# Will this change to a Trainium2 kernel pass its check?

The kernel runs 3 model parts in a row (qformer, siglip, santa) on the 8 cores of one Trainium2 chip. It is written with Tile and Bass and kept as a source tree under src/, which a build step joins into one file. The check builds it, runs it in the instruction-level simulator with the race detector on, and compares the outputs with a reference. The source before the change passes.

## The change

~~~diff
--- a/src/common/matmul.py
+++ b/src/common/matmul.py
@@ -9,12 +9,11 @@
             s.wait("pe", each[i])
         ins = s.kit.pe.matmul(out, lhs_t, rhs, start=start and i == 0, stop=stop and i == last)
     return s.mark("pe", ins)
-def flips(s, moves, after=()):
+def flips(s, moves, after=(), base=0):
     s.wait("pe", *after)
-    eye = s.kit.consts.eye
     for out, in_ in moves:
-        rows = in_.shape[0]
-        ins = s.kit.pe.transpose(out, in_, eye[:rows, :rows])
+        rows = slice(base, base + in_.shape[0])
+        ins = s.kit.pe.transpose(out, in_, s.kit.consts.eye[rows, rows])
     return s.mark("pe", ins)
 def spread(s, out, row, n, start=True):
     return s.op("pe", (), s.kit.pe.matmul, out, row, s.kit.consts.ones[:, :n], start=start, stop=False)
--- a/src/qformer/layer.py
+++ b/src/qformer/layer.py
@@ -40,16 +40,19 @@
 def source_keys(kit, plan, wires, stream):
     with section(kit, "source_keys") as s:
         started = close.residual(s, plan, FIRST, plan.b_o, rows=plan.x)
-        a, b = source.keys(s, plan, (2, 7))
+        a = source.keys(s, plan, 2)
+        b, v_2, third = source.third_head(s, plan, 7, 3, source.pair_weights(s, plan))
         s.op("pool", (), kit.pool.tensor_copy, plan.norm_a[:, :, :], plan.norm_a16[:, :, :])
         gate = s.gate(a)
         s.keep([a], plan.ck_a)
         s.keep([b], plan.ck_b)
         s.banks([a], 2)
-        s.banks([b], 7)
-        s.keep([started], plan.x, plan.b_o, kit.consts.eye, kit.consts.ones)
+        s.banks([b, v_2], 7)
+        s.keep([third], plan.cv)
+        s.banks([third], 3)
+        s.keep([started], plan.x, plan.b_o, kit.consts.ones)
         s.banks([started], *FIRST)
-        s.rest(plan.memT, plan.w_ck, plan.b_ck, plan.norm_a, plan.norm_a16)
+        s.rest(plan.memT, plan.w_ck, plan.w_cv, plan.w_2, plan.v_2, plan.b_ck, plan.norm_a, plan.norm_a16, kit.consts.eye)
     stream.batch("w_v of siglip", gate)
     wires.swap("keys", source.key_swap(plan))
 def first_close(kit, plan, wires):
--- a/src/qformer/loads.py
+++ b/src/qformer/loads.py
@@ -13,8 +13,8 @@
     yield from (load(by_blocks, name) for name in ("w_k", "w_q", "w_v"))
     yield "mem", plan.mem, [(plan.mem[:, i, :], mem[i * 128 : (i + 1) * 128, :]) for i in range(4)]
     yield load(by_blocks, "w_ck")
+    yield load(by_blocks, "w_cv")
     yield "w_o", plan.w_o, mix_rows(plan.w_o, ins["qformer_w_o"])
-    yield load(by_blocks, "w_cv")
     yield load(by_blocks, "w_cq")
     yield "w_co", plan.w_co, mix_rows(plan.w_co, ins["qformer_w_co"])
     yield load(by_blocks, "w_up")
--- a/src/qformer/plan.py
+++ b/src/qformer/plan.py
@@ -29,7 +29,8 @@
         wide = {"cp": bf(128, c.HEADS, c.SOURCE), "cpT": bf(128, c.HEADS * 8, c.HALF)}
         self.cp, self.cpT = lay("act", wide, at=3 * c.DIM * 2).values()
         self.mem = kit.place("mem", "a0", 0, [128, 4, c.SOURCE_DIM])
-        self.memT = kit.place("memT", "a1", 0, [128, c.SOURCE_TILES, c.OWN])
+        after = {"memT": bf(128, c.SOURCE_TILES, c.OWN), "w_2": bf(128, c.SOURCE_TILES, 128), "v_2": bf(128, c.OWN)}
+        self.memT, self.w_2, self.v_2 = lay("a1", after).values()
         self.w_ck, self.w_cv, self.w_o, self.w_co = lay(
             "a2",
             {
--- a/src/qformer/source.py
+++ b/src/qformer/source.py
@@ -1,7 +1,7 @@
 from src.common.matmul import add_col, chain, copy, flips
 from src.qformer import config as c
 K = c.SOURCE_TILES
-LOW = slice(0, 64)
+LOW, HIGH = slice(0, 64), slice(64, 128)
 def turn(s, plan, m, bank, engine, after=()):
     spots = s.kit.bf16(bank).rearrange("p (k n) -> p k n", k=8)
     flipped = flips(s, [(spots[:, k, :], plan.mem[:, m, k::K]) for k in range(8)], after)
@@ -11,23 +11,30 @@
     moves = [(spots[:, k, i * 128 : (i + 1) * 128], plan.mem[:, m + i, 8 + k :: K]) for i in range(2) for k in range(3)]
     flipped = flips(s, moves, after)
     return lambda: copy(s, engine, plan.memT[:, 8:11, m * 128 : (m + 2) * 128], spots, [flipped])
-def keys(s, plan, banks):
-    kit, marks = s.kit, []
-    for bank, rows, cols, dst, bias, engine in (
-        (banks[0], slice(0, 128), slice(0, 128), plan.ck_a, plan.b_ck[:, 0:1], "dve"),
-        (banks[1], LOW, slice(128, 192), plan.ck_b, plan.b_ck[LOW, 1:2], "act"),
-    ):
-        out = kit.f32(bank)[rows, :]
-        done = chain(s, out, [(plan.w_ck[:, t, cols], plan.memT[:, t, :]) for t in range(K)])
-        marks.append(add_col(s, engine, dst[:, 0, :], out, bias, [done]))
-    return marks
+def pair_weights(s, plan):
+    pool = s.kit.pool
+    s.op("pool", (), pool.tensor_copy, plan.w_2[:, :, 0:64], plan.w_ck[:, :, 128:192])
+    return s.op("pool", (), pool.tensor_copy, plan.w_2[:, :, 64:128], plan.w_cv[:, :, 128:192])
+def keys(s, plan, bank):
+    out = s.kit.f32(bank)
+    done = chain(s, out, [(plan.w_ck[:, t, 0:128], plan.memT[:, t, :]) for t in range(K)])
+    return add_col(s, "dve", plan.ck_a[:, 0, :], out, plan.b_ck[:, 0:1], [done])
+def third_head(s, plan, bank, turn_bank, paired):
+    out = s.kit.f32(bank)
+    done = chain(s, out, [(plan.w_2[:, t, :], plan.memT[:, t, :]) for t in range(K)], [paired])
+    k_out = add_col(s, "act", plan.ck_b[:, 0, :], out[LOW, :], plan.b_ck[LOW, 1:2], [done])
+    v_out = copy(s, "dve", plan.v_2[HIGH, :], out[HIGH, :], [done])
+    spots = s.kit.bf16(turn_bank)[:, 0:256].rearrange("p (m n) -> p m n", m=4)
+    moves = [(spots[:, m, :], plan.v_2[HIGH, m * 128 : (m + 1) * 128]) for m in range(4)]
+    flipped = flips(s, moves, [v_out], base=64)
+    return k_out, v_out, copy(s, "dve", plan.cv[:, 0:4, 128:192], spots, [flipped])
 def values(s, plan, m, bank, engine):
     out = s.kit.f32(bank)
     for i in range(2):
         at = slice((m + i) * 128, (m + i + 1) * 128)
-        done = chain(s, out[:, i * 192 : (i + 1) * 192], [(plan.memT[:, t, at], plan.w_cv[:, t, :]) for t in range(K)])
-    rows = plan.cv[:, m : m + 2, :].rearrange("p i n -> p (i n)")
-    return lambda: copy(s, engine, rows, out[:, 0:384], [done])
+        done = chain(s, out[:, i * 128 : (i + 1) * 128], [(plan.memT[:, t, at], plan.w_cv[:, t, 0:128]) for t in range(K)])
+    spots = out[:, 0:256].rearrange("p (i n) -> p i n", i=2)
+    return lambda: copy(s, engine, plan.cv[:, m : m + 2, 0:128], spots, [done])
 def key_swap(plan):
     return [(plan.ck_a[:, 1, :], plan.ck_a[:, 0, :]), (plan.ck_b[:, 1, :], plan.ck_b[:, 0, :])]
 def value_swap(plan):
~~~

## Review

The diff moves a source head's values into source_keys in src/qformer/layer.py, where its keys were computed already, adds tiles w_2 and v_2 and reorders the w_cv load. This read takes lines 1-80 of that file: which sections run before and after source_keys, which banks they use, and where memT, cv and w_cv are next read or written?

~~~text
$ cat -n src/qformer/layer.py | sed -n '1,80p'
1	from src.common.exchange import gather, scatter
2	from src.common.matmul import preload, warm
3	from src.common.order import section
4	from src.qformer import close, cross, fold, mlp, selfattn, source
5	from src.siglip import config as after
6	ROWS = "R p n -> S p R n"
7	FIRST = (6, 1)
8	def self_attention(kit, plan, wires):
9	    consts = kit.consts
10	    with section(kit, "self_attention") as s:
11	        selfattn.biases(s, plan)
12	        warm(s, 5, 7)
13	        turned = selfattn.turn(s, plan)
14	        scores, v_0, v_1 = selfattn.project(s, plan, turned)
15	        evacs = [source.turn(s, plan, 0, 2, "act")]
16	        exps, v_1 = selfattn.soften(s, plan, scores, v_1)
17	        def fill(h):
18	            if h == 0:
19	                evacs.append(source.turn_rest(s, plan, 0, 3, "dve"))
20	            if h == 2:
21	                evacs.append(source.turn(s, plan, 1, 7, "dve"))
22	        marks, _, mixed = selfattn.mix(s, plan, exps, (v_0, v_1), fill)
23	        out = [evac() for evac in evacs]
24	        later = [
25	            source.turn(s, plan, 2, 4, "act"),
26	            source.turn(s, plan, 3, 0, "dve"),
27	            source.turn_rest(s, plan, 2, 5, "act"),
28	        ]
29	        out += [evac() for evac in later]
30	        for mark, bank in zip(out, (2, 3, 7, 4, 0, 5)):
31	            s.banks([mark], bank)
32	        s.keep([mixed[0]], plan.mix1_a)
33	        s.keep([mixed[1]], plan.mix1_b)
34	        s.banks([mixed[0]], 6)
35	        s.banks([mixed[1]], 1)
36	        s.keep([marks[2]], plan.xs, plan.x, plan.xqT, plan.xsT, plan.w_q, plan.w_k, plan.w_v, plan.q_a, plan.q_b, plan.k_a, plan.k_b)
37	        s.keep([marks[2]], plan.v, plan.p, plan.pT, plan.b_q, plan.b_k, plan.b_v)
38	        s.rest(plan.mem, plan.memT, *plan.soft.tensors, consts.eye, consts.ones, consts.zeros)
39	    wires.post("mix1", [gather(plan.all1_a[:, :, :], plan.mix1_a[:, :], ROWS), gather(plan.all1_b[:, :, :], plan.mix1_b[:, :], ROWS)])
40	def source_keys(kit, plan, wires, stream):
41	    with section(kit, "source_keys") as s:
42	        started = close.residual(s, plan, FIRST, plan.b_o, rows=plan.x)
43	        a, b = source.keys(s, plan, (2, 7))
44	        s.op("pool", (), kit.pool.tensor_copy, plan.norm_a[:, :, :], plan.norm_a16[:, :, :])
45	        gate = s.gate(a)
46	        s.keep([a], plan.ck_a)
47	        s.keep([b], plan.ck_b)
48	        s.banks([a], 2)
49	        s.banks([b], 7)
50	        s.keep([started], plan.x, plan.b_o, kit.consts.eye, kit.consts.ones)
51	        s.banks([started], *FIRST)
52	        s.rest(plan.memT, plan.w_ck, plan.b_ck, plan.norm_a, plan.norm_a16)
53	    stream.batch("w_v of siglip", gate)
54	    wires.swap("keys", source.key_swap(plan))
55	def first_close(kit, plan, wires):
56	    with section(kit, "first_pick") as s:
57	        picked = close.pick(s, plan, plan.all1_a, plan.all1_b)
58	        s.keep(picked, plan.mixT)
59	        s.rest(plan.all1_a, plan.all1_b)
60	    with section(kit, "first_close") as s:
61	        projected = close.project(s, plan, FIRST, plan.mixT, plan.w_o)
62	        evacs = []
63	        def fill():
64	            evacs.extend(source.values(s, plan, m, bank, engine) for m, bank, engine in ((0, 4, "act"), (2, 5, "dve")))
65	        normed = close.norm(s, plan, FIRST, (0, 3), projected, plan.x1T, plan.norm_a, fill)
66	        out = [evac() for evac in evacs]
67	        s.keep(out, plan.cv)
68	        s.banks(out[:1], 4)
69	        s.banks(out[1:], 5)
70	        s.keep([normed[2], normed[5]], plan.x1T)
71	        s.banks([normed[2]], 0)
72	        s.banks([normed[5]], 3)
73	        s.banks([normed[2], normed[5]], *FIRST)
74	        s.rest(plan.mixT, plan.xn, plan.w_o, plan.w_cv, plan.memT)
75	        s.rest(plan.norm_a, *plan.stats.tensors, kit.consts.eye, kit.consts.power)
76	    wires.swap("values", source.value_swap(plan))
77	def cross_attention(kit, plan, wires):
78	    with section(kit, "cross_attention") as s:
79	        s.op("pool", (), kit.pool.tensor_copy, plan.norm_c[:, :, :], plan.norm_c16[:, :, :])
80	        asked = cross.queries(s, plan, 2, ())
~~~

Lines 40-76 showed source_keys followed by first_pick and first_close, which reads memT and writes cv on banks 4 and 5. Hazards opened: bytes of w_2 and v_2 in arena a1, order of cv halves and w_cv's load, the wait for bank 3, the timing of the gate on line 45. This read of src/qformer/plan.py, changed by the diff, asks who lies in a1 and where cv and w_cv stand.

~~~text
$ cat -n src/qformer/plan.py | sed -n '1,80p'
1	from src.common.arena import BF16, F32
2	from src.common.norm import Stats
3	from src.common.softmax import Soft
4	from src.qformer import config as c
5	class Plan:
6	    def __init__(self, kit):
7	        bf = lambda *shape: (list(shape), BF16)
8	        lay = kit.line_up
9	        for name, tensor in lay(
10	            "act",
11	            {
12	                "xs": bf(128, 2, c.DIM),
13	                "x": bf(128, c.DIM),
14	                "xqT": bf(128, c.TILES, c.HALF),
15	                "w_q": bf(128, c.TILES, c.COLS),
16	                "w_k": bf(128, c.TILES, c.COLS),
17	                "w_v": bf(128, c.TILES, c.COLS),
18	                "xsT": bf(128, c.TILES, c.POSITIONS),
19	                "q_a": bf(128, c.HALF),
20	                "q_b": bf(64, c.HALF),
21	                "k_a": bf(128, c.POSITIONS),
22	                "k_b": bf(64, c.POSITIONS),
23	                "v": bf(128, 2, c.COLS),
24	                "p": bf(128, c.HEADS, c.POSITIONS),
25	                "pT": bf(128, c.HEADS * 2, c.HALF),
26	            },
27	        ).items():
28	            setattr(self, name, tensor)
29	        wide = {"cp": bf(128, c.HEADS, c.SOURCE), "cpT": bf(128, c.HEADS * 8, c.HALF)}
30	        self.cp, self.cpT = lay("act", wide, at=3 * c.DIM * 2).values()
31	        self.mem = kit.place("mem", "a0", 0, [128, 4, c.SOURCE_DIM])
32	        self.memT = kit.place("memT", "a1", 0, [128, c.SOURCE_TILES, c.OWN])
33	        self.w_ck, self.w_cv, self.w_o, self.w_co = lay(
34	            "a2",
35	            {
36	                "w_ck": bf(128, c.SOURCE_TILES, c.COLS),
37	                "w_cv": bf(128, c.SOURCE_TILES, c.COLS),
38	                "w_o": bf(128, c.TILES, c.DIM),
39	                "w_co": bf(128, c.TILES, c.DIM),
40	            },
41	        ).values()
42	        self.w_up, self.w_down = lay("a3", {"w_up": bf(128, c.TILES, c.HIDDEN), "w_down": bf(128, c.TILES, c.DIM)}).values()
43	        self.ck_a, self.ck_b, self.cv = lay(
44	            "kv", {"ck_a": bf(128, 2, c.OWN), "ck_b": bf(64, 2, c.OWN), "cv": bf(128, 8, c.COLS)}
45	        ).values()
46	        self.w_cq, self.mixT, self.xn, self.x1T, self.x2T, self.hid, self.cq_a, self.cq_b = lay(
47	            "row",
48	            {
49	                "w_cq": bf(128, c.TILES, c.COLS),
50	                "mixT": bf(128, c.TILES, c.HALF),
51	                "xn": bf(128, c.DIM),
52	                "x1T": bf(128, c.TILES, c.HALF),
53	                "x2T": bf(128, c.TILES, c.HALF),
54	                "hid": bf(128, c.TILES, c.HALF),
55	                "cq_a": bf(128, c.HALF),
56	                "cq_b": bf(64, c.HALF),
57	            },
58	        ).values()
59	        self.rows, self.wide = lay("act", {"rows0": ([32, c.DIM], F32), "wide0": bf(32, c.NEXT)}, at=12288).values()
60	        self.wire(kit)
61	        self.vectors(kit)
62	    def wire(self, kit):
63	        bf = lambda *shape: (list(shape), BF16)
64	        placed = kit.line_up(
65	            "wire",
66	            {
67	                "mix1_a": bf(128, c.HALF),
68	                "mix1_b": bf(64, c.HALF),
69	                "all1_a": bf(128, 8, c.HALF),
70	                "all1_b": bf(64, 8, c.HALF),
71	                "mix2_a": bf(128, c.HALF),
72	                "mix2_b": bf(64, c.HALF),
73	                "all2_a": bf(128, 8, c.HALF),
74	                "all2_b": bf(64, 8, c.HALF),
75	                "part": bf(128, c.DIM),
76	                "parts": bf(128, c.DIM),
77	                "xn0T": bf(128, 32 * c.NEXT // 128),
78	                "all_xn0T": bf(128, 8, 32 * c.NEXT // 128),
79	                "y0": bf(32, c.DIM),
80	                "all_y0": bf(128, 2, c.DIM),
~~~

Lines 32-45 of plan.py put memT at offset 0 of a1, so w_2 and v_2 now follow it, and cv lies in kv. Those lines did not show the other tenants of a1. This grep over src/ asks which tiles are placed in a1 or a0 and at which offset.

~~~text
$ grep -rnE '"a[01]"|def (line_up|place|rest|keep|banks|gate|mark|wait|op|f32|bf16)\b|SOURCE_TILES|OWN =|eye\b.*=' src
src/common/arena.py:7:    "a0": 22528,
src/common/arena.py:8:    "a1": 22528,
src/common/arena.py:29:    def place(self, name, zone, at, shape, dtype=BF16):
src/common/arena.py:36:    def line_up(self, zone, items, at=0):
src/common/arena.py:45:    def f32(self, bank):
src/common/arena.py:47:    def bf16(self, bank):
src/common/order.py:17:    def mark(self, line, ins, by=1):
src/common/order.py:21:    def wait(self, engine, *marks):
src/common/order.py:27:    def op(self, engine, after, call, *args, **kwargs):
src/common/order.py:30:    def gate(self, *marks):
src/common/order.py:36:    def keep(self, marks, *tensors):
src/common/order.py:39:    def rest(self, *tensors):
src/common/order.py:41:    def banks(self, marks, *numbers):
src/common/consts.py:22:        self.eye, self.eye4, self.ones, self.ones4, self.fold, self.power, self.eye32, self.fold32, self.zeros, self.spill = at.values()
src/common/consts.py:37:        eye = s.op("dve", [diagonal], dve.tensor_copy, self.eye[:, :], eye32)
src/common/matmul.py:14:    eye = s.kit.consts.eye
src/qformer/config.py:10:OWN = 512
src/qformer/config.py:12:SOURCE_TILES = SOURCE_DIM // 128
src/qformer/source.py:3:K = c.SOURCE_TILES
src/qformer/close.py:14:            ins = kit.pe.matmul(out, kit.consts.eye[:, :], rows[:, at], start=False, stop=False)
src/qformer/close.py:20:        ins = kit.pe.matmul(out[:, t::K], turned[:, t, :], eye[:, 64 * i : 64 * i + 64], start=False, stop=False)
src/qformer/plan.py:31:        self.mem = kit.place("mem", "a0", 0, [128, 4, c.SOURCE_DIM])
src/qformer/plan.py:32:        self.memT = kit.place("memT", "a1", 0, [128, c.SOURCE_TILES, c.OWN])
src/qformer/plan.py:36:                "w_ck": bf(128, c.SOURCE_TILES, c.COLS),
src/qformer/plan.py:37:                "w_cv": bf(128, c.SOURCE_TILES, c.COLS),
src/santa/config.py:8:OWN = 2
src/santa/close.py:7:    s.op("pe", (), kit.pe.matmul, out, kit.consts.eye[rows, rows], x[rows, :], start=False, stop=False)
src/build.py:181:    def place(name):
src/siglip/close.py:16:        s.op("pe", [picked], kit.pe.matmul, out, kit.consts.eye[:, :], plan.x[:, once : once + c.CHUNK], start=False, stop=False)
src/siglip/plan.py:13:            **lay("a1", {"s_w_up": bf(128, c.TILES, c.HIDDEN)}),
src/siglip/plan.py:14:            **lay("a0", {"s_w_down": bf(128, c.HIDDEN_TILES, c.DIM)}),
~~~

The grep showed s_w_up at src/siglip/plan.py line 13 as the other tile in a1, and s_w_down in a0. Whether s_w_up lands after w_2 and v_2 are finished depends on what keep, rest and gate mean. This read of src/common/order.py, which the grep named for them, asks how the kernel builds a section and its marks, and how it declares that tiles are finished.

~~~text
$ cat -n src/common/order.py | sed -n '1,75p'
1	from contextlib import contextmanager
2	ENGINES = ("pe", "act", "dve", "pool")
3	RING = 4
4	VECTORS = 3
5	class Lines:
6	    def __init__(self, tc):
7	        names = [*ENGINES, *(f"load{k}" for k in range(RING)), *(f"vec{k}" for k in range(VECTORS))]
8	        self.semaphores = {name: tc.alloc_semaphore(name) for name in names}
9	        self.gate, self.opened = tc.alloc_semaphore("gate"), 0
10	def whole(tensor):
11	    return tensor[tuple(slice(None) for _ in tensor.shape)]
12	class Section:
13	    def __init__(self, kit, lines, done):
14	        self.kit, self.lines, self.done = kit, lines, done
15	        self.count, self.reached = {}, {}
16	        self.engines = {"pe": kit.pe, "act": kit.act, "dve": kit.dve, "pool": kit.pool, "sp": kit.sp}
17	    def mark(self, line, ins, by=1):
18	        ins.then_inc(self.lines[line], by)
19	        self.count[line] = self.count.get(line, 0) + by
20	        return line, self.count[line]
21	    def wait(self, engine, *marks):
22	        for mark in marks:
23	            line, n = mark
24	            if self.reached.get((engine, line), 0) < n:
25	                self.engines[engine].wait_ge(self.lines[line], n)
26	                self.reached[engine, line] = n
27	    def op(self, engine, after, call, *args, **kwargs):
28	        self.wait(engine, *after)
29	        return self.mark(engine, call(*args, **kwargs))
30	    def gate(self, *marks):
31	        self.wait("pool", *marks)
32	        lines = self.kit.lines
33	        self.kit.pool.nop().then_inc(lines.gate, 1)
34	        lines.opened += 1
35	        return lines.opened
36	    def keep(self, marks, *tensors):
37	        for line, n in marks:
38	            self.done.setdefault((self.lines[line], n), []).extend(whole(t) for t in tensors)
39	    def rest(self, *tensors):
40	        self.keep([*self.count.items()], *tensors)
41	    def banks(self, marks, *numbers):
42	        self.keep(marks, *(self.kit.arena.banks[k] for k in numbers))
43	@contextmanager
44	def section(kit, name):
45	    done = {}
46	    with kit.tc.tile_critical(name=name, done=done):
47	        s = Section(kit, kit.lines.semaphores, done)
48	        yield s
49	        s.rest()
~~~

order.py lines 30-49 showed that rest enters tiles under each counted semaphore in done, and that gate makes pool wait for given marks before adding one to the gate semaphore. Who waits on that gate was not shown. stream.batch on layer.py line 53 takes it: this read of src/common/stream.py asks which loads wait for it.

~~~text
$ cat -n src/common/stream.py | sed -n '1,60p'
1	from src.common.order import RING, section
2	class Stream:
3	    def __init__(self, kit, loads):
4	        self.kit, self.todo, self.turn = kit, list(loads), 0
5	    def batch(self, until, gate=None):
6	        kit = self.kit
7	        with section(kit, "stream") as s:
8	            if gate is not None:
9	                kit.sp.wait_ge(kit.lines.gate, gate)
10	            name, vectors = None, {}
11	            while name != until:
12	                name, tensor, parts = self.todo.pop(0)
13	                if name.startswith("vec"):
14	                    vectors.setdefault(name, []).extend(t for t, _, _ in parts)
15	                    for _, dst, src in parts:
16	                        s.mark(name, kit.sp.dma_start(dst, src), 16)
17	                    continue
18	                marks = []
19	                for dst, src in parts:
20	                    line = f"load{self.turn % RING}"
21	                    self.turn += 1
22	                    if s.count.get(line):
23	                        s.wait("sp", (line, s.count[line]))
24	                    marks.append(s.mark(line, kit.sp.dma_start(dst, src), 16))
25	                s.keep(marks, tensor)
26	            for line, tensors in vectors.items():
27	                s.keep([(line, s.count[line])], *unique(tensors))
28	def unique(tensors):
29	    return {id(tensor): tensor for tensor in tensors}.values()
30	def small(s, line, queue, loads):
31	    for _, dst, src in loads:
32	        mark = s.mark(line, s.engines[queue].dma_start(dst, src), 16)
33	    s.keep([mark], *unique(tensor for tensor, _, _ in loads))
34	def by_rows(name, tensor, src):
35	    return name, tensor, [(tensor[:, :, :], src.rearrange("(k p) n -> p k n", p=128))]
36	def by_blocks(name, tensor, src):
37	    return name, tensor, [(tensor[:, :, :], src.rearrange("(p k) n -> p k n", p=128))]
38	def column(tensor, dst, src):
39	    return tensor, dst, src.rearrange("(p k) -> p k", p=128)
40	def row(tensor, src, at=0):
41	    rows, n = tensor.shape[0], src.shape[0]
42	    src = src.unsqueeze(0)
43	    return tensor, tensor[:, at : at + n], src if rows == 1 else src.to_broadcast([rows, n])
~~~

stream.py lines 8-25 showed a batch pops loads until a named one, so moving w_cv ahead of w_o may change which batch carries which. At line 9 the sp engine waits for the gate. This grep asks in which order the batches, sections and gates are issued, which names end a batch, and when s_w_up is queued.

~~~text
$ grep -rnE '\.batch\(|source_keys|first_close|self_attention\(|cross_attention\(|"w_cv"|"w_o"|s_w_up|s_w_down|w_v of siglip|wires\.(post|swap)|\.gate\(|Stream\(' src
src/schedule.py:32:        stream = Stream(kit, between(loads, vectors, "w_co", "w_v of siglip"))
src/schedule.py:35:        stream.batch("w_o")
src/schedule.py:36:        qformer.self_attention(kit, one, wires)
src/schedule.py:37:        qformer.source_keys(kit, one, wires, stream)
src/schedule.py:38:        qformer.first_close(kit, one, wires)
src/schedule.py:39:        qformer.cross_attention(kit, one, wires)
src/schedule.py:54:        stream.batch("w_o of santa", gate)
src/qformer/layer.py:8:def self_attention(kit, plan, wires):
src/qformer/layer.py:39:    wires.post("mix1", [gather(plan.all1_a[:, :, :], plan.mix1_a[:, :], ROWS), gather(plan.all1_b[:, :, :], plan.mix1_b[:, :], ROWS)])
src/qformer/layer.py:40:def source_keys(kit, plan, wires, stream):
src/qformer/layer.py:41:    with section(kit, "source_keys") as s:
src/qformer/layer.py:45:        gate = s.gate(a)
src/qformer/layer.py:53:    stream.batch("w_v of siglip", gate)
src/qformer/layer.py:54:    wires.swap("keys", source.key_swap(plan))
src/qformer/layer.py:55:def first_close(kit, plan, wires):
src/qformer/layer.py:60:    with section(kit, "first_close") as s:
src/qformer/layer.py:76:    wires.swap("values", source.value_swap(plan))
src/qformer/layer.py:77:def cross_attention(kit, plan, wires):
src/qformer/layer.py:101:    wires.post("mix2", [gather(plan.all2_a[:, :, :], plan.mix2_a[:, :], ROWS), gather(plan.all2_b[:, :, :], plan.mix2_b[:, :], ROWS)])
src/qformer/layer.py:113:        gate = s.gate(projected[0])
src/qformer/layer.py:132:    stream.batch("w_o a of siglip", gate)
src/qformer/layer.py:133:    wires.post("parts", [scatter(plan.parts[:, :], plan.part[:, :], "R (S r) n -> S (R r) n")])
src/qformer/layer.py:138:        gate = s.gate(summed)
src/qformer/layer.py:145:    stream.batch("w_o b of siglip", gate)
src/qformer/layer.py:146:    wires.post("xn0", [gather(plan.all_xn0T[:, :, :], plan.xn0T[:, :], ROWS)])
src/qformer/layer.py:148:    wires.post("y0", [gather(plan.all_y0[:, :, :], plan.y0[:, :], "R (t r) n -> S (R r) t n", t=2)])
src/qformer/plan.py:37:                "w_cv": bf(128, c.SOURCE_TILES, c.COLS),
src/qformer/plan.py:38:                "w_o": bf(128, c.TILES, c.DIM),
src/qformer/loads.py:16:    yield "w_o", plan.w_o, mix_rows(plan.w_o, ins["qformer_w_o"])
src/qformer/loads.py:17:    yield load(by_blocks, "w_cv")
src/santa/layer.py:25:    wires.post("qkv", [scatter(plan.received[:, :, :], plan.sent[:, :], "R (S b) n -> S b R n")])
src/santa/layer.py:31:        gate = s.gate(values)
src/santa/layer.py:40:    wires.post("mix", [gather(plan.all_mix[:, :, :], plan.mix[:, :], ROWS)])
src/siglip/layer.py:13:        gate = s.gate(arrived[0])
src/siglip/layer.py:27:    stream.batch("w_up of siglip", gate)
src/siglip/layer.py:29:    wires.post("mix3", [scatter(plan.all_a[:, :, :], plan.mix_a[:, :, :], "R p S n -> S p R n"), thin])
src/siglip/layer.py:38:        gate = s.gate(arrived)
src/siglip/layer.py:42:    stream.batch("v of santa", gate)
src/siglip/layer.py:62:    wires.post("parts3", [scatter(plan.parts[:, :], plan.part[:, :], "R (S r) n -> S (R r) n")])
src/siglip/layer.py:67:        gate = s.gate(summed)
(46 lines in all)
~~~

The grep showed batch "w_o" at schedule.py line 35 before self_attention and batch "w_v of siglip" after source_keys, so w_cv now loads in the first batch; the name in which s_w_up is queued was not shown. Section counts start at zero each time, so what tile_critical does with done, semaphores and entry waits decides. Where in lib/concourse is that defined?

~~~text
$ grep -rnE 'tile_critical|class .*Critical|def .*critical|critical.*(semaphore|sem|done)|done=' lib/concourse
(library or docs, not printed)
~~~

The grep pointed to lib/concourse/tile_rust.pyi, line 849, where tile_critical is declared. What done promises about a section's tiles decides the w_2 and v_2 bytes, the shared eye and bank 3. What do those lines say about entry waits, per-tile release and semaphore counts that carry across sections?

~~~text
$ cat -n lib/concourse/tile_rust.pyi | sed -n '845,924p'
(library or docs, not printed)
~~~

The stub at tile_rust.pyi lines 849-855 showed only the signature, so it did not say what done promises. docs/ holds pages on Tile; this grep asks which page states the rule for done in tile_critical, namely its entry waits and what a tile that is listed, listed twice or missing means for later users.

~~~text
$ grep -rnE '`?done`?( maps|=| may| must| names| lists)|`done`|tile_critical.*(entry|enter|starts|wait)|(each|every) engine.*(first|entry).*section' docs
(library or docs, not printed)
~~~

The grep pointed to docs/trainium-docs/programming-models/02-tile.md, lines 118-160, which hold the rule: the values in done count from the section's entry, and if several keys list the same tile, it is done with once every one of those values has been reached. Does the full passage show what happens to overlapping placed memory and waits of one engine on another inside the section?

~~~text
$ cat -n docs/trainium-docs/programming-models/02-tile.md | sed -n '118,166p'
(library or docs, not printed)
~~~

02-tile.md lines 153-154 showed that with done= Tile holds back each instruction of a section until earlier work on the tensors that it touches is finished and, except between the instructions of one body, orders accesses to tensors to which alloc_sbuf_tensor_at gave common bytes and different names. Between a body's instructions it adds no waits (line 118), so source_keys' own waits remain to be checked. The diff changes flips in src/common/matmul.py: is the fourth argument of chain a wait before the first matmul, and what do copy and add_col wait for?

~~~text
$ cat -n src/common/matmul.py | sed -n '1,60p'
1	from concourse import mybir
2	ALU = mybir.AluOpType
3	ACT = mybir.ActivationFunctionType
4	def chain(s, out, pairs, after=(), start=True, stop=True, each=None):
5	    s.wait("pe", *after)
6	    last = len(pairs) - 1
7	    for i, (lhs_t, rhs) in enumerate(pairs):
8	        if each:
9	            s.wait("pe", each[i])
10	        ins = s.kit.pe.matmul(out, lhs_t, rhs, start=start and i == 0, stop=stop and i == last)
11	    return s.mark("pe", ins)
12	def flips(s, moves, after=()):
13	    s.wait("pe", *after)
14	    eye = s.kit.consts.eye
15	    for out, in_ in moves:
16	        rows = in_.shape[0]
17	        ins = s.kit.pe.transpose(out, in_, eye[:rows, :rows])
18	    return s.mark("pe", ins)
19	def spread(s, out, row, n, start=True):
20	    return s.op("pe", (), s.kit.pe.matmul, out, row, s.kit.consts.ones[:, :n], start=start, stop=False)
21	def add_col(s, engine, out, in_, col, after=(), scale=None):
22	    if engine == "act":
23	        return s.op("act", after, s.kit.act.activation, out, in_, ACT.Identity, bias=col)
24	    call = s.engines[engine].tensor_scalar
25	    if scale is None:
26	        return s.op(engine, after, call, out, in_, col, None, ALU.add)
27	    return s.op(engine, after, call, out, in_, col, scale, ALU.add, ALU.mult)
28	def preload(s, func):
29	    spill = s.kit.consts.spill[:, :]
30	    return s.op("act", (), s.kit.act.activation, spill, s.kit.consts.zeros[:, 0:1], func)
31	def warm(s, n, bank):
32	    kit = s.kit
33	    for _ in range(n):
34	        ins = kit.pe.matmul(kit.f32(bank), kit.consts.zeros[:, :128], kit.consts.zeros[:, :], start=True, stop=True)
35	    return s.mark("pe", ins)
36	def affine_col(s, engine, out, in_, gain, bias, after=()):
37	    if engine == "act":
38	        return s.op("act", after, s.kit.act.activation, out, in_, ACT.Identity, bias=bias, scale=gain)
39	    return s.op(engine, after, s.engines[engine].tensor_scalar, out, in_, gain, bias, ALU.mult, ALU.add)
40	def copy(s, engine, out, in_, after=(), scale=None):
41	    if scale is not None and engine != "act":
42	        return s.op(engine, after, s.engines[engine].tensor_scalar, out, in_, scale, None, ALU.mult)
43	    if engine == "act":
44	        return s.op("act", after, s.kit.act.activation, out, in_, ACT.Copy, scale=1.0 if scale is None else scale)
45	    return s.op(engine, after, s.engines[engine].tensor_copy, out, in_)
~~~

matmul.py lines 4-11 and 40-45 showed that chain waits on paired before its first matmul and copy waits on its marks, so the waits inside third_head hold. Still open: whether a1 has room, how arena names placements, the widths, and which batch carries s_w_up. Does this grep for sizes, placements and load order settle those?

~~~text
$ grep -rnE 'tensor_at|raise|^ *at \+=|^(DIM|COLS|HIDDEN|SOURCE_DIM|SOURCE|HALF) =|"(w_v|w_up|w_down|w_k)"|def between|lay\("a|psum|bitcast' src
src/schedule.py:59:def between(loads, vectors, first, last):
src/common/norm.py:45:        at += width
src/common/arena.py:25:        self.banks = [nc.alloc_psum_tensor(f"bank{i}", [128, 512], F32) for i in range(8)]
src/common/arena.py:35:        return self.nc.alloc_sbuf_tensor_at(name, list(shape), dtype, offset=self.base + start + at)
src/common/arena.py:43:            at += (need + 31) // 32 * 32
src/common/arena.py:48:        return self.banks[bank][:, :].bitcast(BF16)
src/qformer/config.py:1:DIM = 768
src/qformer/config.py:4:HALF = 128
src/qformer/config.py:8:COLS = HEAD * HEADS
src/qformer/config.py:9:SOURCE = 1024
src/qformer/config.py:11:SOURCE_DIM = 1408
src/qformer/config.py:13:HIDDEN = 768
src/qformer/plan.py:16:                "w_k": bf(128, c.TILES, c.COLS),
src/qformer/plan.py:17:                "w_v": bf(128, c.TILES, c.COLS),
src/qformer/plan.py:30:        self.cp, self.cpT = lay("act", wide, at=3 * c.DIM * 2).values()
src/qformer/plan.py:42:        self.w_up, self.w_down = lay("a3", {"w_up": bf(128, c.TILES, c.HIDDEN), "w_down": bf(128, c.TILES, c.DIM)}).values()
src/qformer/plan.py:59:        self.rows, self.wide = lay("act", {"rows0": ([32, c.DIM], F32), "wide0": bf(32, c.NEXT)}, at=12288).values()
src/qformer/loads.py:13:    yield from (load(by_blocks, name) for name in ("w_k", "w_q", "w_v"))
src/qformer/loads.py:20:    yield load(by_blocks, "w_up")
src/qformer/loads.py:21:    yield load(by_rows, "w_down")
src/santa/config.py:1:DIM = 2048
src/santa/config.py:9:COLS = OWN * HEAD
src/santa/plan.py:9:            **lay("a4", {"t_w": bf(128, c.TILES, c.COLS + 2 * c.THIN)}),
src/santa/plan.py:10:            **lay("a2", {"w_kv": bf(128, 2, c.TILES, c.THIN)}),
src/santa/plan.py:11:            **lay("a3", {"t_k": bf(128, 6, 5, 128), "t_v": bf(128, c.BLOCK, 3, 128)}),
src/santa/plan.py:12:            **lay("act", {"t_kT": bf(128, c.BLOCK, c.KEYS), "t_w_o": bf(128, c.TILES, c.COLS)}),
src/santa/loads.py:10:    yield "w_kv of santa", plan.w_kv, [(plan.w_kv[:, i, :, :], blocks(name)) for i, name in enumerate(("w_k", "w_v"))]
src/siglip/config.py:1:DIM = 1152
src/siglip/config.py:4:HALF = 128
src/siglip/config.py:8:COLS = HEAD * HEADS
src/siglip/config.py:10:HIDDEN = 1076
src/siglip/plan.py:11:            **lay("a4", {f"w_{n}": bf(128, c.TILES, c.COLS) for n in "qkv"}),
src/siglip/plan.py:12:            **lay("a2", {"s_w_o": bf(128, c.TILES, c.DIM)}),
src/siglip/plan.py:13:            **lay("a1", {"s_w_up": bf(128, c.TILES, c.HIDDEN)}),
src/siglip/plan.py:14:            **lay("a0", {"s_w_down": bf(128, c.HIDDEN_TILES, c.DIM)}),
src/siglip/plan.py:40:        at += 2 * 2 * c.DIM + 64 + 96
src/siglip/loads.py:5:    for name in ("w_q", "w_k", "w_v"):
~~~

The grep showed source width 1408, bank-sized PSUM tensors, alloc_sbuf_tensor_at placements and 32-byte alignment, so w_2 and v_2 fit in a1; w_v of siglip lies in a4. It did not show which batch carries s_w_up. Does the run on the changed kernel bear out a pass?

## Verdict

1. The change computes the third head's keys and values together through w_2, transposes v_2 into cv columns 128-191, and leaves first_close the other 128 columns.
2. Memory: memT takes 11*512*2 = 11264 bytes, w_2 11*128*2 = 2816, v_2 512*2 = 1024; the sum 15104 is below a1's 22528 (arena.py:8). s_w_up shares a1 (siglip/plan.py:13). Its batch was not seen. The tiles bear different names, alloc_sbuf_tensor_at places them (arena.py:35) and rest lists w_2 and v_2, so Tile orders accesses across this section's edges to the bytes they share (02-tile.md line 154).
3. Waits inside the section: chain waits for paired, the second pool copy (matmul.py:4-5). The copy to v_2 waits for the chain, flips for v_out, the copy to cv for flips.
4. Banks: 7 is released on both its readers, 3 on third. With done=, Tile makes the body's instructions wait for earlier work on these banks.
5. Loads: w_cv now precedes w_o, where schedule.py:35 ends the first batch, before source_keys. The pool copies therefore do not need the load behind their own gate; gate(a) still waits on dve only, so no cycle appears.
6. cv: source_keys and first_close write disjoint columns, both listed in done, before the value swap (layer.py:76).
7. Values: eye[64:128, 64:128] is an identity block, and w_2 keeps w_ck's and w_cv's row order. The base-64 transpose weighs most: its acceptance by the simulator was not read, but it likely holds. The change likely passes.

Forecast: passes.

## The check

~~~text
tile_stack_qformer_siglip_santa.py: 38 modules, 1762 lines
Relative error of output 0 in the simulator: 4.840e-03
Relative error of output 1 in the simulator: 5.901e-03
Relative error of output 2 in the simulator: 6.652e-03
1 passed
~~~

## What the pass rests on

The run passed with relative errors of at most 6.652e-03, so the forecast held; it did not show which order carries it. The diff's w_cv move and schedule.py lines 35-37 point to the load order: source_keys is traced between the two batches. What does the check say with w_cv back behind w_o?

The load order in src/qformer/loads.py guards the pool copy of w_cv into w_2. The first batch ends at w_o and is traced before source_keys; the next is traced after it. With w_cv behind w_o, its load falls into the later batch, so no load of w_cv is traced before pool's read of it. The copy should then take w_cv bytes that nothing has written.

~~~diff
--- a/src/qformer/loads.py
+++ b/src/qformer/loads.py
@@ -13,8 +13,8 @@
     yield from (load(by_blocks, name) for name in ("w_k", "w_q", "w_v"))
     yield "mem", plan.mem, [(plan.mem[:, i, :], mem[i * 128 : (i + 1) * 128, :]) for i in range(4)]
     yield load(by_blocks, "w_ck")
+    yield "w_o", plan.w_o, mix_rows(plan.w_o, ins["qformer_w_o"])
     yield load(by_blocks, "w_cv")
-    yield "w_o", plan.w_o, mix_rows(plan.w_o, ins["qformer_w_o"])
     yield load(by_blocks, "w_cq")
     yield "w_co", plan.w_co, mix_rows(plan.w_co, ins["qformer_w_co"])
     yield load(by_blocks, "w_up")
~~~

Bad read: the simulator likely reports an uninitialized read of w_cv by the pool tensor_copy in pair_weights, source.py, the second of its two copies; no deadlock, since the load is traced later.

~~~text
tile_stack_qformer_siglip_santa.py: 38 modules, 1762 lines
E   concourse.bass_interp.WorkerFailure: Worker process crashed during simulation: 2 (exit code 1), 5 (exit code 1), 7 (exit code 1), 8 (exit code 1)
E   Worker 2 raised RuntimeError: Attempt to read data for sbuf tensor timed_kernel/w_cv_127 (id: 38) accessed memory that's uninitialized [len(self.mem_ids) = 162]
E   caused by RuntimeError: in instruction I-566: OpDebugInfo(OpDebugInfoData { op_name: None, tensorizer_id: None, filename: Some("tile_stack_qformer_siglip_santa.py"), lineno: Some(199), bass_funcname: Some("common_order__Section.op"), kernel_name: Some("test_tile_stack_qformer_siglip_santa:timed_kernel"), 
E   (The other workers' errors are in this exception's `raised`, and on stderr.)
1 failed
~~~

## Why

In src/qformer/loads.py the change puts w_cv ahead of w_o. The batch at src/schedule.py line 35 ends at w_o and is traced before source_keys, so the load of w_cv is traced ahead of pair_weights, which copies part of w_cv into w_2 on pool. The changed kernel passed. With only that order reversed, worker 2 reported an uninitialized read of w_cv in an instruction issued through Section.op. The runs do not isolate the waits on paired and v_out, the placement of w_2 and v_2 in a1, or the base-64 transpose.

In the source before the change and in the changed kernel, which both passed, the load of w_cv was traced before the first section that reads it; in the version that failed, it was traced after the section source_keys, which already read it.

Read before the verdict: src/qformer/layer.py:1-80, src/qformer/plan.py:1-80, src/common/order.py:1-75, src/common/stream.py:1-60, lib/concourse/tile_rust.pyi:845-924, docs/trainium-docs/programming-models/02-tile.md:118-166, src/common/matmul.py:1-60.
